# Will this change to a Trainium2 kernel pass its check?

The kernel runs 3 model parts in a row (bertl, olmo1, exaone) on the 8 cores of one Trainium2 chip. It is written with Tile and Bass and kept as a source tree under src/, which a build step joins into one file. The check builds it, runs it in the instruction-level simulator with the race detector on, and compares the outputs with a reference. The source before the change passes.

## The change

~~~diff
--- a/src/common/arena.py
+++ b/src/common/arena.py
@@ -5,7 +5,7 @@
 END = WORK + 78592
 SIZE = {BF: 2, F32: 4}
 CONSTANTS = {
-    "tab": (0, [128, 612], BF),
+    "tab": (0, [128, 560], BF),
     "ones_f": (1248, [128, 128], F32),
     "ones_h": (1760, [128, 2, 128], BF),
     "eps": (2272, [128, 2], F32),
@@ -24,7 +24,7 @@
     "one_col": (11168, [128, 1], F32),
 }
 BERTL = {
-    "tab_f": (53248, [128, 612], F32),
+    "tab_f": (53248, [128, 560], F32),
     "xb": (0, [128, 3, 1024], BF),
     "xo": (8704, [96, 1024], BF),
     "xt": (10752, [128, 8, 384], BF),
@@ -105,16 +105,16 @@
     "qf_sq": (48320, [128, 48], F32),
     "root3": (48512, [128, 2, 48], F32),
     "qr": (48896, [128, 5, 16], BF),
-    "qp": (49056, [128, 8, 4, 16], BF),
-    "stat3": (50688, [64, 8], F32),
-    "prod": (50816, [64, 4, 16], F32),
+    "qp": (49056, [128, 4, 2, 8, 4], BF),
+    "stat3": (50688, [128, 8], F32),
+    "prod": (51584, [64, 4, 8, 4], F32),
     "vn": (51072, [16, 64], BF),
     "d3e": (61440, [128, 8, 256], BF),
-    "p3": (65536, [64, 1024], BF),
-    "pt3": (67584, [128, 8, 64], BF),
-    "diag": (68608, [64, 16, 64], F32),
-    "mix3": (72704, [64, 64], F32),
-    "mix3e": (72960, [64, 4, 64], BF),
+    "p3": (65536, [128, 1024], BF),
+    "pt3": (67584, [128, 8, 128], BF),
+    "diag": (69632, [128, 4, 64], F32),
+    "mix3": (72704, [128, 64], F32),
+    "mix3e": (72960, [128, 4, 64], BF),
     "mt3": (73472, [128, 2, 16], BF),
     "sq3": (73536, [128, 16, 16], F32),
     "part3": (74560, [128, 16], F32),
@@ -128,8 +128,13 @@
     "gate3": (78336, [128, 4, 16], F32),
     "one_row": (67712, [1, 128], F32),
 }
-def share(k, a, b):
-    return k.span[a][0] < k.span[b][1] and k.span[b][0] < k.span[a][1]
+def kin(k, name):
+    found, todo = {name}, [name]
+    while todo:
+        lo, hi = k.span[todo.pop()]
+        todo += (new := {n for n, (a, b) in k.span.items() if a < hi and lo < b} - found)
+        found |= new
+    return found
 def place(k):
     nc = k.nc
     base = (nc.sbuf_base + 31) // 32 * 32
--- a/src/common/tables.py
+++ b/src/common/tables.py
@@ -1,12 +1,9 @@
 import numpy as np
 I = np.arange(128)
-HB = np.arange(64)
-def pair_columns():
-    a = np.zeros((128, 8, 16))
-    for j in range(8):
-        a[:64, j, 2 * j] = 1.0
-        a[64:, j, 2 * j + 1] = 1.0
-    return a.reshape(128, 128)
+D64 = np.arange(64)
+USED, SEQ, HEAD = I % 32 < 16, I // 32 * 4 + I % 32 // 4, I % 4
+def rows(table):
+    return table * USED[:, None]
 def rotation(width):
     a, half = np.zeros((128, 128)), width // 2
     for base in range(0, 128, width):
@@ -19,7 +16,7 @@
     d = np.arange(32)
     for which, lo in enumerate((0, 64, 0)):
         for base in (0, 64):
-            plain[lo + HB, which, base + HB] = 1.0
+            plain[lo + D64, which, base + D64] = 1.0
             rot[lo + d + 32, which, base + d] = -1.0
             rot[lo + d, which, base + d + 32] = 1.0
     return plain.reshape(128, 384), rot.reshape(128, 384)
@@ -28,10 +25,11 @@
     "causal": np.where(I[None, :] > I[:, None], -1e30, 0.0),
     "rot128": rotation(128),
     "sum16": I[:, None] % 16 == np.arange(16)[None, :],
-    "pair": pair_columns(),
-    "same_b": HB[:, None] % 16 == np.arange(16)[None, :],
-    "same_h": HB[:, None] // 16 == np.arange(4)[None, :],
-    "spread_b": np.arange(16)[:, None] == HB[None, :] % 16,
+    "pair": (2 * (np.arange(8) // 4)[None, :] + (I // 64)[:, None] == np.arange(8)[None, :] % 4),
+    "same_b": rows(SEQ[:, None] == np.arange(16)[None, :]),
+    "same_h": rows(HEAD[:, None] == np.arange(4)[None, :]),
+    "own": rows(SEQ[:, None] % 4 == np.arange(4)[None, :]),
+    "spread_b": rows(SEQ[:, None] == np.arange(16)[None, :]).T,
 }
 EXACT = {
     "mean64": (I[:, None] // 64 == I[None, :] // 64) / 64.0,
--- a/src/exaone/query.py
+++ b/src/exaone/query.py
@@ -1,7 +1,7 @@
 from src.common.banks import emptied, filled, work
 from src.common.exchange import ARRIVED, gather
 from src.common.norms import rsqrt
-from src.common.kit import ACT, ALU, EXP_LN, over_tiles
+from src.common.kit import ACT, ALU, EXP_LN
 from src.common.stream import fetched, rows_view, slot
 from src.exaone import plan
 from src.exaone.config import EPS
@@ -31,6 +31,8 @@
         mm = k.pe.matmul(k.bank[b][:16, :64], x[:, m, :], wkv[:, 1, m, :], start=m == 0, stop=m == 15)
     mm.then_inc(k.ready[b])
     b, r = work(u)
+    k.dve.memset(k.t["qp"][:, :, :, 4:, :], 0.0)
+    k.dve.memset(k.t["prod"][:, :, 4:, :], 0.0)
     k.dve.memset(k.t["qf"][:, 2], 0.0).then_inc(k.sem("e_qf"))
     k.dve.wait_ge(k.sem("e_qf"), 1)
     k.dve.wait_ge(*filled(k, work, u))
@@ -65,8 +67,10 @@
     k.dve.tensor_copy(qr[:, :4].rearrange("p (t h) b -> p h t b", h=2), ps[:, :4].rearrange("p (h t) b -> p h t b", h=2))
     k.dve.tensor_copy(qr[:, 4], ps[:, 4]).then_inc(k.free[b])
     k.dve.wait_ge(*emptied(k, work, base("rotate")))
-    pair = k.tab["pair"].rearrange("p (j b) -> p j b", j=8)
-    blocks = [128, 8, 4, 16]
-    k.dve.tensor_tensor(k.t["qp"][:], qr[:, :4].unsqueeze(1).to_broadcast(blocks), pair.unsqueeze(2).to_broadcast(blocks), ALU.mult).then_inc(k.sem("e_qp"))
-    k.dve.tensor_tensor(k.t["prod"][:], qr[:64, :4], over_tiles(qr[:64, 4], 4), ALU.mult).then_inc(k.sem("e_qp"))
+    grouped = qr[:, :4].rearrange("p h (g b) -> p g b h", g=4)
+    for jj in range(2):
+        mask = k.tab["pair"][:, jj * 4 : jj * 4 + 4].unsqueeze(1).unsqueeze(3).to_broadcast([128, 4, 4, 4])
+        k.dve.tensor_tensor(k.t["qp"][:, :, jj, :4, :], grouped, mask, ALU.mult).then_inc(k.sem("e_qp"))
+    key = qr[:64, 4].rearrange("p (g b) -> p g b", g=4).unsqueeze(3).to_broadcast([64, 4, 4, 4])
+    k.dve.tensor_tensor(k.t["prod"][:, :, :4, :], grouped[:64], key, ALU.mult).then_inc(k.sem("e_qp"))
 
--- a/src/exaone/softmax.py
+++ b/src/exaone/softmax.py
@@ -7,30 +7,32 @@
     return k.t["stat3"][:, c : c + 1]
 def score(k):
     u = base("score", ring=2)
-    k.pe.wait_ge(k.sem("e_qp"), 2)
+    k.pe.wait_ge(k.sem("e_qp"), 3)
     b, r = work(base("score"))
     k.pe.wait_ge(k.free[b], r)
-    k.pe.matmul(k.bank[b][:64, :1], k.t["prod"][:].rearrange("p h b -> p (h b)"), k.t["one_col"][:64, :], start=True, stop=True).then_inc(k.ready[b])
+    k.pe.matmul(k.bank[b][:, :1], k.t["prod"][:].rearrange("p g b h -> p (g b h)"), k.t["one_col"][:64, :], start=True, stop=True).then_inc(k.ready[b])
     for z in range(2):
         b, r = hold(u + z)
         k.pe.wait_ge(k.free[b], r)
-        for j in range(8):
-            mm = k.pe.matmul(k.bank[b][:64, :], k.t["qp"][:, j].rearrange("p h b -> p (h b)"), k.t["kt"][:, j, z * 512 : z * 512 + 512], start=j == 0, stop=j == 7)
+        for jj in range(2):
+            for g in range(4):
+                q = k.t["qp"][:, g, jj].rearrange("p b h -> p (b h)")
+                mm = k.pe.matmul(k.bank[b][32 * g : 32 * g + 32, :], q, k.t["kt"][:, 2 * g + jj, z * 512 : z * 512 + 512], start=jj == 0, stop=jj == 1)
         mm.then_inc(k.ready[b])
     new, rn = work(base("score"))
-    both = k.psum[:64, hold(u)[0] * 512 : hold(u)[0] * 512 + 1024]
+    both = k.psum[:, hold(u)[0] * 512 : hold(u)[0] * 512 + 1024]
     for z in range(2):
         k.dve.wait_ge(*filled(k, hold, u + z))
     k.dve.tensor_reduce(col(k, MAX), both, X, ALU.max).then_inc(k.sem("e_soft"))
     k.dve.wait_ge(k.sem("e_soft"), 1)
     k.dve.wait_ge(k.ready[new], rn + 1)
-    k.dve.tensor_scalar(col(k, BIAS), col(k, MAX), k.bank[new][:64, :1], -SCALE, ALU.max, ALU.mult).then_inc(k.sem("e_soft"))
+    k.dve.tensor_scalar(col(k, BIAS), col(k, MAX), k.bank[new][:, :1], -SCALE, ALU.max, ALU.mult).then_inc(k.sem("e_soft"))
     k.act.preload_act_table_set(EXP_LN)
     k.act.wait_ge(k.sem("e_soft"), 2)
     for z in range(2):
         b, r = hold(u + z)
-        k.act.activation(k.t["p3"][:, z * 512 : z * 512 + 512], k.bank[b][:64, :], ACT.Exp, bias=col(k, BIAS), scale=SCALE, accum_out=col(k, SUM0 + z)).then_inc(k.free[b])
-    k.act.activation(col(k, NEW), k.bank[new][:64, :1], ACT.Exp, bias=col(k, BIAS), scale=SCALE).then_inc(k.free[new])
+        k.act.activation(k.t["p3"][:, z * 512 : z * 512 + 512], k.bank[b], ACT.Exp, bias=col(k, BIAS), scale=SCALE, accum_out=col(k, SUM0 + z)).then_inc(k.free[b])
+    k.act.activation(col(k, NEW), k.bank[new][:, :1], ACT.Exp, bias=col(k, BIAS), scale=SCALE).then_inc(k.free[new])
     k.dve.wait_ge(*emptied(k, work, base("score")))
     k.dve.tensor_scalar(col(k, TOTAL), col(k, SUM0), col(k, SUM1), col(k, NEW), ALU.add, ALU.add).then_inc(k.sem("e_soft"))
     k.dve.wait_ge(k.sem("e_soft"), 3)
@@ -42,8 +44,8 @@
         k.pe.wait_ge(*emptied(k, hold, u + z))
     k.pe.wait_ge(k.free[b], r)
     for a in range(8):
-        last = k.pe.transpose(half_words(k, b)[:, a * 64 : a * 64 + 64], k.t["p3"][:, a * 128 : a * 128 + 128], k.tab["ident"][:64, :64])
+        last = k.pe.transpose(half_words(k, b)[:, a * 128 : a * 128 + 128], k.t["p3"][:, a * 128 : a * 128 + 128], k.tab["ident"])
     last.then_inc(k.ready[b])
     k.dve.wait_ge(k.ready[b], r + 1)
-    k.dve.tensor_copy(k.t["pt3"][:], half_words(k, b)[:, :512].rearrange("p (a c) -> p a c", a=8)).then_inc(k.free[b])
+    k.dve.tensor_copy(k.t["pt3"][:], half_words(k, b).rearrange("p (a c) -> p a c", a=8)).then_inc(k.free[b])
 
--- a/src/exaone/values.py
+++ b/src/exaone/values.py
@@ -1,45 +1,42 @@
-from src.common.banks import emptied, filled, hold, turn, work
+from src.common.banks import emptied, turn, work
 from src.common.kit import ALU, X, over_tiles, over_tokens
 from src.common.stream import fetched, slot
 from src.exaone import plan
 from src.exaone.softmax import INV, NEW, col
 from src.order import base
 def mix(k):
-    u = base("mix3", ring=2)
+    u = base("mix3")
     k.pe.wait_ge(*emptied(k, turn, base("weights", ring=1)))
     k.pe.wait_ge(*emptied(k, work, base("project") + 1))
-    b, r = work(base("mix3"))
+    b, r = work(u)
     k.pe.wait_ge(k.free[b], r)
-    k.pe.matmul(k.bank[b][:64, :64], k.tab["spread_b"][:16, :], k.t["vn"][:], start=True, stop=True).then_inc(k.ready[b])
+    k.pe.matmul(k.bank[b][:, :64], k.tab["spread_b"][:16, :], k.t["vn"][:], start=True, stop=True).then_inc(k.ready[b])
     for z in range(2):
         fetched(k, k.pe, plan.N_V + z)
-        v = slot(k, plan.N_V + z).rearrange("p (b a d) -> p b a d", b=8, a=8)
-        b, r = hold(u + z)
-        k.pe.wait_ge(k.free[b], r)
-        for a in range(8):
-            mm = k.pe.matmul(k.bank[b][:64, :], k.t["pt3"][:, a, :], v[:, :, a, :], start=a == 0, stop=a == 7)
-        mm.then_inc(k.ready[b])
-    diag, own = k.t["diag"], k.tab["same_b"][:64, :]
-    for z in range(2):
-        b, r = hold(u + z)
-        k.dve.wait_ge(*filled(k, hold, u + z))
-        k.dve.tensor_tensor(diag[:, 8 * z : 8 * z + 8], k.bank[b][:64, :].rearrange("p (b d) -> p b d", b=8), over_tokens(own[:, 8 * z : 8 * z + 8], 64), ALU.mult).then_inc(k.free[b])
-    for z in range(2):
-        k.dve.wait_ge(*emptied(k, hold, u + z))
-    k.dve.tensor_reduce(k.t["mix3"][:], diag[:].rearrange("p b d -> p d b"), X, ALU.add).then_inc(k.sem("e_mix"))
-    b, r = work(base("mix3"))
+    b, r = work(u + 1)
+    k.pe.wait_ge(k.free[b], r)
+    for a in range(8):
+        for g in range(4):
+            v = slot(k, plan.N_V + g // 2).rearrange("p (b a d) -> p b a d", b=8, a=8)[:, g % 2 * 4 : g % 2 * 4 + 4, a, :]
+            mm = k.pe.matmul(k.bank[b][32 * g : 32 * g + 32, :256], k.t["pt3"][:, a, 32 * g : 32 * g + 32], v, start=a == 0, stop=a == 7)
+    mm.then_inc(k.ready[b])
+    k.dve.wait_ge(k.ready[b], r + 1)
+    k.dve.tensor_tensor(k.t["diag"][:], k.bank[b][:, :256].rearrange("p (b d) -> p b d", b=4), over_tokens(k.tab["own"], 64), ALU.mult).then_inc(k.free[b])
+    k.dve.wait_ge(k.free[b], r + 1)
+    k.dve.tensor_reduce(k.t["mix3"][:], k.t["diag"][:].rearrange("p b d -> p d b"), X, ALU.add).then_inc(k.sem("e_mix"))
+    b, r = work(u)
     k.dve.wait_ge(k.sem("e_mix"), 1)
     k.dve.wait_ge(k.ready[b], r + 1)
-    k.dve.scalar_tensor_tensor(k.t["mix3"][:], k.bank[b][:64, :64], col(k, NEW), k.t["mix3"][:], ALU.mult, ALU.add).then_inc(k.free[b])
-    k.dve.wait_ge(*emptied(k, work, base("mix3")))
+    k.dve.scalar_tensor_tensor(k.t["mix3"][:], k.bank[b][:, :64], col(k, NEW), k.t["mix3"][:], ALU.mult, ALU.add).then_inc(k.free[b])
+    k.dve.wait_ge(k.free[b], r + 1)
     k.dve.wait_ge(k.sem("e_soft"), 4)
-    k.dve.scalar_tensor_tensor(k.t["mix3e"][:], over_tiles(k.t["mix3"][:], 4), col(k, INV), over_tokens(k.tab["same_h"][:64, :], 64), ALU.mult, ALU.mult).then_inc(k.sem("e_mix"))
+    k.dve.scalar_tensor_tensor(k.t["mix3e"][:], over_tiles(k.t["mix3"][:], 4), col(k, INV), over_tokens(k.tab["same_h"], 64), ALU.mult, ALU.mult).then_inc(k.sem("e_mix"))
 def mixed(k):
     b, r = work(base("mixed"))
     k.pe.wait_ge(k.sem("e_mix"), 2)
     k.pe.wait_ge(k.free[b], r)
     for z in range(2):
-        mm = k.pe.matmul(k.bank[b][:, z * 16 : z * 16 + 16], k.t["mix3e"][:, 2 * z : 2 * z + 2, :], k.tab["same_b"][:64, :], start=True, stop=True)
+        mm = k.pe.matmul(k.bank[b][:, z * 16 : z * 16 + 16], k.t["mix3e"][:, 2 * z : 2 * z + 2, :], k.tab["same_b"], start=True, stop=True)
     mm.then_inc(k.ready[b])
     k.dve.wait_ge(k.ready[b], r + 1)
     k.dve.tensor_copy(k.t["mt3"][:], k.bank[b][:, :32].rearrange("p (z b) -> p z b", z=2)).then_inc(k.free[b])
--- a/src/order.py
+++ b/src/order.py
@@ -21,7 +21,7 @@
 ORDER = MIDDLE + LAST
 USES = {"scores": (1, 0, 0), "weigh": (0, 0, 0), "turned": (0, 1, 0), "mix": (0, 0, 1), "op": (1, 0, 0), "sum": (1, 0, 0), "mean": (0, 0, 1), "scale": (0, 0, 1)}
 USES |= {"keys": (0, 1, 0), "gate": (1, 0, 0), "up": (0, 0, 0), "down": (1, 0, 0), "red": (1, 0, 0), "rows": (0, 2, 0), "hand_over": (0, 0, 0)}
-USES |= {"project": (2, 0, 0), "head_norm": (1, 0, 0), "rotate": (1, 0, 0), "score": (1, 0, 2), "weights": (0, 1, 0), "mix3": (1, 0, 2), "mixed": (1, 0, 0)}
+USES |= {"project": (2, 0, 0), "head_norm": (1, 0, 0), "rotate": (1, 0, 0), "score": (1, 0, 2), "weights": (0, 1, 0), "mix3": (2, 0, 0), "mixed": (1, 0, 0)}
 USES |= {"o3": (1, 0, 0), "x31": (1, 0, 0), "x31_norm": (1, 0, 0), "gu3": (1, 0, 0), "d3": (1, 0, 0), "fin": (1, 0, 0), "fin_norm": (1, 0, 0), "fin_rows": (0, 2, 0)}
 BASE = {}
 _at = (plan.W_END, plan.T_END, plan.L_END)
--- a/src/schedule.py
+++ b/src/schedule.py
@@ -59,8 +59,9 @@
     done = {(k.sem("r_y0"), AT_RANK0): [k.dram["y0"][:, :]], (k.sem("y0_own"), 16): [k.dram["y0"][:, :]], (k.sem("end"), 1): [k.psum[:]]}
     for t in range(4):
         done[k.sem(f"rows_own{t}"), 1] = [k.t[f"rows{t}"][:]]
+    kin = {n: arena.kin(k, n) for n in ends}
     for name, tensor in k.t.items():
-        end = ends.get(name) or next((ends[n] for n in ends if arena.share(k, n, name)), (k.sem("end"), 1))
+        end = ends.get(name) or next((ends[n] for n in kin if name in kin[n]), (k.sem("end"), 1))
         done.setdefault(end, []).append(tensor[:])
     return done
 def body(k, pid):
~~~

## Review

The diff moves or reshapes several tiles in src/common/arena.py (qp, prod, stat3, p3, pt3, diag, mix3) and replaces share with kin. Which tiles occupy the bytes 48000 to 78592 beside these, and in which dictionaries of the file are they listed?

~~~text
$ cat -n src/common/arena.py | sed -n '1,80p'
1	from src.common.kit import BF, F32
2	SLOTS, SLOT = 15, 8192
3	CONST, RING = 0, 11264
4	WORK = RING + SLOTS * SLOT
5	END = WORK + 78592
6	SIZE = {BF: 2, F32: 4}
7	CONSTANTS = {
8	    "tab": (0, [128, 612], BF),
9	    "ones_f": (1248, [128, 128], F32),
10	    "ones_h": (1760, [128, 2, 128], BF),
11	    "eps": (2272, [128, 2], F32),
12	    "b_vec": (2304, [128, 70], F32),
13	    "b_raw": (2656, [70, 128], BF),
14	    "scaled_bq": (2912, [128, 2], F32),
15	    "y0": (3072, [128, 8, 96], BF),
16	    "y0_rows": (4608, [96, 1024], BF),
17	    "trig": (6656, [128, 2, 512], BF),
18	    "o_vec": (8704, [128, 32], F32),
19	    "e_vec": (8832, [128, 32], F32),
20	    "e_gain": (8960, [128, 2], F32),
21	    "turn": (8992, [128, 3, 128], F32),
22	    "mean64": (10528, [128, 128], F32),
23	    "hid3": (11040, [128, 4, 16], BF),
24	    "one_col": (11168, [128, 1], F32),
25	}
26	BERTL = {
27	    "tab_f": (53248, [128, 612], F32),
28	    "xb": (0, [128, 3, 1024], BF),
29	    "xo": (8704, [96, 1024], BF),
30	    "xt": (10752, [128, 8, 384], BF),
31	    "xot": (16896, [128, 8, 96], BF),
32	    "q": (18432, [128, 2, 384], BF),
33	    "k": (19968, [128, 2, 384], BF),
34	    "v": (21504, [128, 3, 256], BF),
35	    "p": (23040, [128, 4, 384], BF),
36	    "pt0": (26112, [128, 2, 3, 384], BF),
37	    "pt1": (53248, [128, 2, 3, 384], BF),
38	    "stat": (30720, [128, 3, 12], F32),
39	    "mix": (30880, [128, 8, 2, 3, 16], BF),
40	    "mixr": (32416, [128, 8, 96], BF),
41	    "x1": (33952, [128, 8, 96], F32),
42	    "sq": (37024, [128, 8, 96], BF),
43	    "rstd": (38560, [128, 2, 96], F32),
44	    "h1": (39328, [128, 8, 96], BF),
45	    "x1n": (40864, [128, 8, 96], F32),
46	    "hid": (43936, [128, 2, 16, 96], BF),
47	    "h1_peer": (10752, [128, 8, 96], BF),
48	    "y_peer": (12288, [128, 8, 96], BF),
49	    "y_part": (68608, [128, 8, 96], BF),
50	    "y": (50080, [128, 8, 96], F32),
51	}
52	OLMO1 = {
53	    "nt": (0, [128, 8, 8, 64], BF),
54	    "nord": (8192, [128, 8, 512], BF),
55	    "ab": (16384, [128, 2, 2, 512], BF),
56	    "diag_g": (18432, [128, 16, 128], BF),
57	    "q2": (20480, [128, 2, 512], BF),
58	    "k2": (22528, [128, 2, 512], BF),
59	    "v2": (24576, [128, 4, 256], BF),
60	    "p2": (26624, [128, 4, 512], BF),
61	    "pt2": (30720, [128, 2, 1280], BF),
62	    "n0": (53248, [128, 8, 64], F32),
63	    "n0_sq": (55296, [128, 8, 64], BF),
64	    "nb": (56320, [128, 8, 64], BF),
65	    "root2": (50176, [128, 2, 64], F32),
66	    "o_raw": (57856, [32, 128], BF),
67	    "trig_raw": (58112, [128, 2, 4, 2, 64], BF),
68	    "fsum": (60416, [128, 2, 96], F32),
69	    "stat2": (50688, [128, 3, 8], F32),
70	    "part_o0": (16384, [128, 2048], BF),
71	    "part_o1": (8192, [128, 2048], BF),
72	    "recv_o0": (39936, [128, 2048], BF),
73	    "recv_o1": (44032, [128, 2048], BF),
74	    "recv_o2": (61440, [128, 2048], BF),
75	    "recv_o3": (65536, [128, 2048], BF),
76	    "ht0": (0, [128, 8, 16, 32], BF),
77	    "ht1": (8192, [128, 8, 16, 32], BF),
78	    "hid2": (16384, [128, 8, 256], BF),
79	    "gate": (20480, [128, 2, 256], F32),
80	    "recv": (22528, [128, 2, 2048], BF),
~~~

These lines give offsets in bytes per partition and list OLMO1 tiles such as root2 at 50176, stat2 at 50688 and recv_o2 at 61440. Reading on in the same file: which tiles lie beside qp, prod, vn, p3, pt3, diag and mix3, and how does place turn them into spans?

~~~text
$ cat -n src/common/arena.py | sed -n '81,160p'
81	    "part": (30720, [128, 2048], BF),
82	    "x2": (35840, [128, 16, 64], F32),
83	    "c2": (53248, [128, 2, 16, 32], F32),
84	    "sq2": (57344, [128, 2, 16, 32], BF),
85	    "hb": (59392, [128, 2, 16, 32], BF),
86	    "mix2": (48128, [128, 2, 512], BF),
87	    "y1t": (51200, [128, 4, 16, 16], BF),
88	    "rows0": (53248, [128, 2048], BF),
89	    "rows1": (57344, [128, 2048], BF),
90	    "rows2": (0, [128, 2048], BF),
91	    "rows3": (4096, [128, 2048], BF),
92	    "kt": (61440, [128, 8, 1024], BF),
93	    "ones_g": (77824, [128, 128], F32),
94	}
95	EXAONE = {
96	    "dup": (61440, [128, 2, 3, 128], F32),
97	    "cs_raw": (64512, [1, 2, 32], BF),
98	    "cs": (64640, [1, 2, 128], F32),
99	    "e_raw": (65664, [32, 128], BF),
100	    "gain_raw": (65920, [2, 2, 64], BF),
101	    "turn_sin": (66176, [128, 3, 128], F32),
102	    "x3e": (39936, [128, 8, 256], BF),
103	    "o3e": (44032, [128, 8, 256], BF),
104	    "qf": (48128, [128, 3, 16], F32),
105	    "qf_sq": (48320, [128, 48], F32),
106	    "root3": (48512, [128, 2, 48], F32),
107	    "qr": (48896, [128, 5, 16], BF),
108	    "qp": (49056, [128, 8, 4, 16], BF),
109	    "stat3": (50688, [64, 8], F32),
110	    "prod": (50816, [64, 4, 16], F32),
111	    "vn": (51072, [16, 64], BF),
112	    "d3e": (61440, [128, 8, 256], BF),
113	    "p3": (65536, [64, 1024], BF),
114	    "pt3": (67584, [128, 8, 64], BF),
115	    "diag": (68608, [64, 16, 64], F32),
116	    "mix3": (72704, [64, 64], F32),
117	    "mix3e": (72960, [64, 4, 64], BF),
118	    "mt3": (73472, [128, 2, 16], BF),
119	    "sq3": (73536, [128, 16, 16], F32),
120	    "part3": (74560, [128, 16], F32),
121	    "t3": (74624, [128, 16, 16], F32),
122	    "x31": (75648, [128, 16, 16], F32),
123	    "x31b": (76672, [128, 16, 16], BF),
124	    "o3m": (77184, [128, 256], BF),
125	    "d3m": (65536, [128, 256], BF),
126	    "y2": (66048, [128, 16, 16], BF),
127	    "y2_rows": (68608, [16, 2048], BF),
128	    "gate3": (78336, [128, 4, 16], F32),
129	    "one_row": (67712, [1, 128], F32),
130	}
131	def share(k, a, b):
132	    return k.span[a][0] < k.span[b][1] and k.span[b][0] < k.span[a][1]
133	def place(k):
134	    nc = k.nc
135	    base = (nc.sbuf_base + 31) // 32 * 32
136	    slab = nc.alloc_sbuf_tensor("slab", [128, END // 4], F32)
137	    areas = [(CONST, RING, CONSTANTS), (WORK, END, BERTL), (WORK, END, OLMO1), (WORK, END, EXAONE)]
138	    areas.append((RING, WORK, {f"slot{i}": (i * SLOT, [128, SLOT // 2], BF) for i in range(SLOTS)}))
139	    for start, end, plan in areas:
140	        for name, (at, shape, dtype) in plan.items():
141	            size = SIZE[dtype]
142	            for n in shape[1:]:
143	                size *= n
144	            assert start + at + size <= end, name
145	            k.span[name] = (start + at, start + at + size)
146	            k.t[name] = nc.alloc_sbuf_tensor_at(name, shape, dtype, offset=base + start + at)
~~~

The lines show that prod, moved to 51584 with 512 bytes, overlaps y1t (51200 to 53248) in the OLMO1 plan, and qp at 49056 lies over mix2 (48128 to 50176); both now take a memset early in query.py. The diff also puts kin in schedule.py. What order of stages and what end semaphores does schedule.py give?

~~~text
$ cat -n src/schedule.py | sed -n '1,80p'
1	from concourse import mybir
2	from src.bertl import attention as b_attention
3	from src.bertl import ffn as b_ffn
4	from src.bertl import loads as b_loads
5	from src.bertl import norm_a as b_norm_a
6	from src.bertl import norm_m as b_norm_m
7	from src.bertl import oproj as b_oproj
8	from src.bertl import plan as b_plan
9	from src.bertl import qkv as b_qkv
10	from src.bertl import rows as b_rows
11	from src.bertl import turn_x as b_turn_x
12	from src.bertl.config import OWN, PEER, VEC_ROWS
13	from src.bertl.config import VECTORS as B_VECTORS
14	from src.bertl.config import tensors as b_tensors
15	from src.common import arena, banks, constants, stream
16	from src.common.exchange import ARRIVED, AT_RANK0, SENT, rows_sent
17	from src.common.kit import BF, CORES, Kit
18	from src.exaone import ffn as e_ffn
19	from src.exaone import final as e_final
20	from src.exaone import keys as e_keys
21	from src.exaone import loads as e_loads
22	from src.exaone import project_out as e_out
23	from src.exaone import query as e_query
24	from src.exaone import setup as e_setup
25	from src.exaone import softmax as e_softmax
26	from src.exaone import values as e_values
27	from src.olmo1 import attention as o_attention
28	from src.olmo1 import down as o_down
29	from src.olmo1 import fold as o_fold
30	from src.olmo1 import gate_up as o_gate_up
31	from src.olmo1 import handoff as o_handoff
32	from src.olmo1 import loads as o_loads
33	from src.olmo1 import norm_m as o_norm_m
34	from src.olmo1 import oproj as o_oproj
35	from src.olmo1 import plan as o_plan
36	from src.olmo1 import qkv as o_qkv
37	from src.olmo1 import reduce as o_reduce
38	from src.olmo1 import trig as o_trig
39	from src.olmo1.config import tensors as o_tensors
40	from src.order import ORDER
41	def run(tc, ins, outs):
42	    k = Kit(tc, ins, outs)
43	    nc = tc.nc
44	    arena.place(k)
45	    banks.place(k)
46	    pid = k.sp.partition_id()
47	    k.dram["y0"] = nc.dram_tensor("y0_rows_dram", [768, 1024], BF)
48	    with tc.tile_critical(name="layers", done=finished(k)):
49	        body(k, pid)
50	    for arm in tc.SwitchCoreId([mybir.EngineType.SP], n=128):
51	        if arm.logical % CORES == 0:
52	            nc.sync.dma_start(out=outs[0][:, :], in_=k.dram["y0"][:, :])
53	            for t in range(4):
54	                if t == 3:
55	                    nc.sync.dma_start(out=outs[2][:, :], in_=k.t["y2_rows"][:])
56	                nc.sync.dma_start(out=outs[1][t * 128 : t * 128 + 128, :], in_=k.t[f"rows{t}"][:])
57	def finished(k):
58	    ends = {f"rows{t}": (k.sem(f"r_y1_{t}"), AT_RANK0) for t in range(4)} | {"y2_rows": (k.sem("y2_done"), 1)}
59	    done = {(k.sem("r_y0"), AT_RANK0): [k.dram["y0"][:, :]], (k.sem("y0_own"), 16): [k.dram["y0"][:, :]], (k.sem("end"), 1): [k.psum[:]]}
60	    for t in range(4):
61	        done[k.sem(f"rows_own{t}"), 1] = [k.t[f"rows{t}"][:]]
62	    for name, tensor in k.t.items():
63	        end = ends.get(name) or next((ends[n] for n in ends if arena.share(k, n, name)), (k.sem("end"), 1))
64	        done.setdefault(end, []).append(tensor[:])
65	    return done
66	def body(k, pid):
67	    constants.fetch(k)
68	    constants.fetch_rows(k, k.act, k.t["b_raw"], [b_tensors(k)[n] for n in B_VECTORS], "b_vec_in")
69	    k.pool.wait_ge(k.sem("full1"), 32)
70	    constants.fetch_rows(k, k.pool, k.t["o_raw"], [o_tensors(k)[n] for n in ("g_a", "g_m")], "o_vec_in")
71	    o_loads.fetch_small(k)
72	    e_loads.fetch_small(k)
73	    loads = b_loads.weight_loads(k) + o_loads.weight_loads(k, e_loads.keys(k)) + e_loads.weight_loads(k)
74	    stream_loads(k, loads, pid)
75	    bertl(k)
76	    olmo1(k)
77	    for step in ORDER:
78	        STEPS[step[0]](k, *step[1:])
79	    end(k)
80	def stream_loads(k, loads, pid):
~~~

The diff changes USES for mix3 in src/order.py to two work banks and no hold banks, and prod and qp now receive memsets in the project stage. In which order do the stages run, and where does project stand against the last users of y1t and mix2?

~~~text
$ cat -n src/order.py | sed -n '1,50p'
1	from src.olmo1 import plan
2	def attention():
3	    ops = [("op", t, n) for t in range(2) for n in range(4)]
4	    out = []
5	    for i in range(13):
6	        out += [("scores", i)] * (i < 8) + [("weigh", i - 1)] * (1 <= i < 9) + [("turned", i - 3)] * (3 <= i < 11)
7	        if i == 8:
8	            out += [("mix", 0, 0), ("mix", 0, 1)]
9	        out += ops[2 * (i - 9) : 2 * (i - 8)] if i > 8 else []
10	    return out + [("mix", 1, 0), ("mix", 1, 1)]
11	def ops(t):
12	    return [("op", t, n) for n in range(4)]
13	MIDDLE = attention() + ops(2) + ops(3) + [("sum", 0), ("sum", 1), ("mean", 0), ("scale", 0)]
14	MIDDLE += [("sum", 2), ("sum", 3), ("mean", 1), ("keys", 0), ("keys", 1), ("scale", 1), ("keys", 2), ("keys", 3)]
15	G = [[(z, 1, i) for z in ("gate", "up")] for i in range(8)]
16	D = [[("down", t, n) for n in range(4)] for t in range(4)]
17	LAST = [(z, 0, i) for i in range(8) for z in ("gate", "up")] + D[0] + D[1] + [("red", 0), ("hand_over",), *G[0], ("rows", 0), *G[1], G[2][0]]
18	LAST += [("project",), G[2][1], ("head_norm",), G[3][0], ("rotate",), G[3][1], ("score",), G[4][0], ("red", 1), G[4][1], ("weights",), ("rows", 1), ("mix3",)]
19	LAST += [*G[5], ("mixed",), ("o3",), *G[6], *G[7], D[2][0], ("x31",), D[2][1], ("x31_norm",), *D[2][2:], ("gu3",), D[3][0], ("d3",), *D[3][1:]]
20	LAST += [("red", 2), ("rows", 2), ("fin",), ("fin_norm",), ("red", 3), ("rows", 3), ("fin_rows",)]
21	ORDER = MIDDLE + LAST
22	USES = {"scores": (1, 0, 0), "weigh": (0, 0, 0), "turned": (0, 1, 0), "mix": (0, 0, 1), "op": (1, 0, 0), "sum": (1, 0, 0), "mean": (0, 0, 1), "scale": (0, 0, 1)}
23	USES |= {"keys": (0, 1, 0), "gate": (1, 0, 0), "up": (0, 0, 0), "down": (1, 0, 0), "red": (1, 0, 0), "rows": (0, 2, 0), "hand_over": (0, 0, 0)}
24	USES |= {"project": (2, 0, 0), "head_norm": (1, 0, 0), "rotate": (1, 0, 0), "score": (1, 0, 2), "weights": (0, 1, 0), "mix3": (1, 0, 2), "mixed": (1, 0, 0)}
25	USES |= {"o3": (1, 0, 0), "x31": (1, 0, 0), "x31_norm": (1, 0, 0), "gu3": (1, 0, 0), "d3": (1, 0, 0), "fin": (1, 0, 0), "fin_norm": (1, 0, 0), "fin_rows": (0, 2, 0)}
26	BASE = {}
27	_at = (plan.W_END, plan.T_END, plan.L_END)
28	for _step in ORDER:
29	    BASE[_step] = _at
30	    _at = tuple(x + y for x, y in zip(_at, USES[_step[0]]))
31	def base(*step, ring=0):
32	    return BASE[step][ring]
~~~

The order is red 0, hand_over, rows 0, project, then score, red 1, weights, rows 1, mix3, and schedule.py shows that done maps a semaphore count to tiles. Since prod (51584 to 52096) lies in y1t, which lines of src/ write or read y1t, mix2, prod and qp, and which semaphore lines are tied to them?

~~~text
$ grep -rnE '"(y1t|mix2|prod|qp|root2|stat2)"|e_qp|e_qf|e_mix|"y"\]' src
src/olmo1/norm_m.py:16:    c, root = k.t["c2"][:, half], k.t["root2"]
src/olmo1/reduce.py:14:    k.dve.tensor_tensor(k.t["y1t"][:, t], ps, k.t["x2"][:, :, t * 16 : t * 16 + 16], ALU.add).then_inc(k.free[b])
src/olmo1/reduce.py:26:            last = k.pe.transpose(half_words(k, b)[:16, m * 128 : m * 128 + 128], k.t["y1t"][:, t, 8 * z + m, :], k.tab["ident"])
src/olmo1/handoff.py:8:    y0, n0, root = k.t["y0"][:, :, 32:96], k.t["n0"], k.t["root2"]
src/olmo1/attention.py:18:    k.dve.tensor_reduce(k.t["stat2"][:, 0, u : u + 1], ps[:, :n], X, ALU.max, negate=True).then_inc(k.sem("o_max"))
src/olmo1/attention.py:22:    stat = k.t["stat2"]
src/olmo1/attention.py:25:    n, stat = u // 2 * 128 + 128, k.t["stat2"]
src/olmo1/attention.py:59:    k.act.copy(k.t["mix2"][:, j, half * 256 : half * 256 + 256], k.bank[b][:, :256]).then_inc(k.free[b])
src/olmo1/oproj.py:16:        mm = k.pe.matmul(k.bank[b], k.t["mix2"][:, j, t * 128 : t * 128 + 128], w[:, j, n * 512 : n * 512 + 512], start=j == 0, stop=j == 1)
src/bertl/norm_m.py:7:    y, root, vec = k.t["y"], k.t["rstd"], k.t["b_vec"]
src/bertl/ffn.py:74:        op = k.dve.scalar_tensor_tensor(k.t["y"][:, m, :], k.bank[b][:, m % 4 * TOK : m % 4 * TOK + TOK], k.t["b_vec"][:, BD + m : BD + m + 1],
src/bertl/ffn.py:80:            norms.add_tiles(k, k.t["y"][:, m - 3 : m + 1, :], k.t["fsum"][:, m // 4, :])
src/common/arena.py:65:    "root2": (50176, [128, 2, 64], F32),
src/common/arena.py:69:    "stat2": (50688, [128, 3, 8], F32),
src/common/arena.py:86:    "mix2": (48128, [128, 2, 512], BF),
src/common/arena.py:87:    "y1t": (51200, [128, 4, 16, 16], BF),
src/common/arena.py:108:    "qp": (49056, [128, 8, 4, 16], BF),
src/common/arena.py:110:    "prod": (50816, [64, 4, 16], F32),
src/exaone/query.py:11:    gather(k, k.t["x3e"][:], k.t["y1t"][:, 0].rearrange("p m c -> p (m c)"), "r_e_x", "R p f -> S p R f")
src/exaone/query.py:34:    k.dve.memset(k.t["qf"][:, 2], 0.0).then_inc(k.sem("e_qf"))
src/exaone/query.py:35:    k.dve.wait_ge(k.sem("e_qf"), 1)
src/exaone/query.py:53:    k.dve.tensor_tensor(qf, qf, root[:, 1], ALU.mult).then_inc(k.sem("e_qf"))
src/exaone/query.py:58:    k.pe.wait_ge(k.sem("e_qf"), 2)
src/exaone/query.py:70:    k.dve.tensor_tensor(k.t["qp"][:], qr[:, :4].unsqueeze(1).to_broadcast(blocks), pair.unsqueeze(2).to_broadcast(blocks), ALU.mult).then_inc(k.sem("e_qp"))
src/exaone/query.py:71:    k.dve.tensor_tensor(k.t["prod"][:], qr[:64, :4], over_tiles(qr[:64, 4], 4), ALU.mult).then_inc(k.sem("e_qp"))
src/exaone/values.py:29:    k.dve.tensor_reduce(k.t["mix3"][:], diag[:].rearrange("p b d -> p d b"), X, ALU.add).then_inc(k.sem("e_mix"))
src/exaone/values.py:31:    k.dve.wait_ge(k.sem("e_mix"), 1)
src/exaone/values.py:36:    k.dve.scalar_tensor_tensor(k.t["mix3e"][:], over_tiles(k.t["mix3"][:], 4), col(k, INV), over_tokens(k.tab["same_h"][:64, :], 64), ALU.mult, ALU.mult).then_inc(k.sem("e_mix"))
src/exaone/values.py:39:    k.pe.wait_ge(k.sem("e_mix"), 2)
src/exaone/softmax.py:10:    k.pe.wait_ge(k.sem("e_qp"), 2)
src/exaone/softmax.py:13:    k.pe.matmul(k.bank[b][:64, :1], k.t["prod"][:].rearrange("p h b -> p (h b)"), k.t["one_col"][:64, :], start=True, stop=True).then_inc(k.ready[b])
src/exaone/softmax.py:18:            mm = k.pe.matmul(k.bank[b][:64, :], k.t["qp"][:, j].rearrange("p h b -> p (h b)"), k.t["kt"][:, j, z * 512 : z * 512 + 512], start=j == 0, stop=j == 7)
~~~

With the order red 0, rows 0, project, score, red 1 known and y1t in question, the red step is bound through o_reduce in schedule.py. In src/olmo1/reduce.py, which engine writes y1t at which part, after which waits, and does anything there wait on the score stage?

~~~text
$ cat -n src/olmo1/reduce.py | sed -n '1,60p'
1	from src.common.banks import emptied, filled, half_words, turn, work
2	from src.common.exchange import ARRIVED, give_credit, to_rank0
3	from src.common.kit import ALU
4	from src.order import base
5	def run(k, t):
6	    b, r = work(base("red", t))
7	    k.pe.wait_ge(k.sem(f"r_o_part{t}"), ARRIVED)
8	    k.pe.wait_ge(k.free[b], r)
9	    for m in range(16):
10	        mm = k.pe.matmul(k.bank[b][:, m * 16 : m * 16 + 16], k.t["recv"][:, t % 2, m * 128 : m * 128 + 128], k.tab["sum16"], start=True, stop=True)
11	    mm.then_inc(k.ready[b])
12	    k.dve.wait_ge(k.ready[b], r + 1)
13	    ps = k.bank[b][:, :256].rearrange("p (m c) -> p m c", m=16)
14	    k.dve.tensor_tensor(k.t["y1t"][:, t], ps, k.t["x2"][:, :, t * 16 : t * 16 + 16], ALU.add).then_inc(k.free[b])
15	    if t < 2:
16	        k.pool.wait_ge(*filled(k, work, base("red", t)))
17	        give_credit(k, f"r_o_credit{t}")
18	def rows(k, t):
19	    k.pe.wait_ge(*emptied(k, work, base("red", t)))
20	    dst = k.t[f"rows{t}"][:16, :]
21	    for z in range(2):
22	        u = base("rows", t, ring=1) + z
23	        b, r = turn(u)
24	        k.pe.wait_ge(k.free[b], r)
25	        for m in range(8):
26	            last = k.pe.transpose(half_words(k, b)[:16, m * 128 : m * 128 + 128], k.t["y1t"][:, t, 8 * z + m, :], k.tab["ident"])
27	        last.then_inc(k.ready[b])
28	        engine = (k.act, k.dve)[z]
29	        engine.wait_ge(*filled(k, turn, u))
30	        out, src = dst[:, z * 1024 : z * 1024 + 1024], half_words(k, b)[:16, :]
31	        copy = k.act.copy(out, src) if z == 0 else k.dve.tensor_copy(out, src)
32	        copy.then_inc(k.free[b])
33	        k.pool.wait_ge(*emptied(k, turn, u))
34	    k.pool.sem_inc(k.sem(f"rows_own{t}"), 1)
35	    to_rank0(k, lambda rank: k.t[f"rows{t}"][16 * rank : 16 * rank + 16, :], dst, f"r_y1_{t}")
~~~

The order list puts rows 0 ahead of project, with *G[1] and G[2][0] between them; the new memsets stand in project. In src/exaone/query.py, what stands ahead of the memsets on the DVE, and does a wait there cover the readers of mix2 and of y1t?

~~~text
$ cat -n src/exaone/query.py | sed -n '1,72p'
1	from src.common.banks import emptied, filled, work
2	from src.common.exchange import ARRIVED, gather
3	from src.common.norms import rsqrt
4	from src.common.kit import ACT, ALU, EXP_LN, over_tiles
5	from src.common.stream import fetched, rows_view, slot
6	from src.exaone import plan
7	from src.exaone.config import EPS
8	from src.order import base
9	def hand_over(k):
10	    k.pool.wait_ge(*emptied(k, work, base("red", 0)))
11	    gather(k, k.t["x3e"][:], k.t["y1t"][:, 0].rearrange("p m c -> p (m c)"), "r_e_x", "R p f -> S p R f")
12	def rows_in(k):
13	    return k.t["x3e"][:, 0].rearrange("p (m b) -> p m b", m=16)
14	def project(k):
15	    x, u = rows_in(k), base("project")
16	    wq, wkv = rows_view(slot(k, plan.N_Q), 16, 256), slot(k, plan.N_KV)[:, :2048].rearrange("p (z m n) -> p z m n", z=2, m=16)
17	    k.pe.wait_ge(k.sem("r_e_x"), ARRIVED)
18	    fetched(k, k.pe, plan.N_Q)
19	    fetched(k, k.pe, plan.N_KV)
20	    b, r = work(u)
21	    k.pe.wait_ge(k.free[b], r)
22	    for h in range(3):
23	        out = k.bank[b][:, h * 16 : h * 16 + 16] if h < 2 else k.bank[b][:64, 32:48]
24	        for m in range(16):
25	            w = wq[:, m, h * 128 : h * 128 + 128] if h < 2 else wkv[:, 0, m, :]
26	            mm = k.pe.matmul(out, w, x[:, m, :], start=m == 0, stop=m == 15)
27	    mm.then_inc(k.ready[b])
28	    b, r = work(u + 1)
29	    k.pe.wait_ge(k.free[b], r)
30	    for m in range(16):
31	        mm = k.pe.matmul(k.bank[b][:16, :64], x[:, m, :], wkv[:, 1, m, :], start=m == 0, stop=m == 15)
32	    mm.then_inc(k.ready[b])
33	    b, r = work(u)
34	    k.dve.memset(k.t["qf"][:, 2], 0.0).then_inc(k.sem("e_qf"))
35	    k.dve.wait_ge(k.sem("e_qf"), 1)
36	    k.dve.wait_ge(*filled(k, work, u))
37	    k.dve.tensor_copy(k.t["qf"][:, :2].rearrange("p h b -> p (h b)"), k.bank[b][:, :32])
38	    k.dve.tensor_copy(k.t["qf"][:64, 2], k.bank[b][:64, 32:48]).then_inc(k.free[b])
39	    b, r = work(u + 1)
40	    k.act.wait_ge(*filled(k, work, u + 1))
41	    k.act.copy(k.t["vn"][:], k.bank[b][:16, :64]).then_inc(k.free[b])
42	def head_norm(k):
43	    qf, root = k.t["qf"][:].rearrange("p h b -> p (h b)"), k.t["root3"]
44	    b, r = work(base("head_norm"))
45	    k.act.wait_ge(*emptied(k, work, base("project")))
46	    k.act.activation(k.t["qf_sq"][:], qf, ACT.Square).then_inc(k.sem("e_sq"))
47	    k.pe.wait_ge(k.sem("e_sq"), 1)
48	    k.pe.wait_ge(k.free[b], r)
49	    k.pe.matmul(k.bank[b][:, :48], k.t["mean64"][:], k.t["qf_sq"][:], start=True, stop=True).then_inc(k.ready[b])
50	    k.act.preload_act_table_set(EXP_LN)
51	    rsqrt(k, k.bank[b][:, :48], root[:, 0], root[:, 1], k.t["eps"][:, EPS : EPS + 1], (k.ready[b], r + 1), k.free[b], (k.free[b], r + 1), k.sem("e_root"))
52	    k.dve.wait_ge(k.sem("e_root"), 1)
53	    k.dve.tensor_tensor(qf, qf, root[:, 1], ALU.mult).then_inc(k.sem("e_qf"))
54	def rotate(k):
55	    b, r = work(base("rotate"))
56	    ps = k.bank[b][:, :80].rearrange("p (h b) -> p h b", h=5)
57	    k.pe.wait_ge(k.sem("e_turn"), 7)
58	    k.pe.wait_ge(k.sem("e_qf"), 2)
59	    k.pe.wait_ge(k.free[b], r)
60	    for par in range(2):
61	        k.pe.matmul(ps[:, 2 * par : 2 * par + 2, :], k.t["turn"][:, par, :], k.t["qf"][:, :2], start=True, stop=True)
62	    k.pe.matmul(ps[:, 4, :], k.t["turn"][:, 2, :], k.t["qf"][:, 2], start=True, stop=True).then_inc(k.ready[b])
63	    k.dve.wait_ge(k.ready[b], r + 1)
64	    qr = k.t["qr"]
65	    k.dve.tensor_copy(qr[:, :4].rearrange("p (t h) b -> p h t b", h=2), ps[:, :4].rearrange("p (h t) b -> p h t b", h=2))
66	    k.dve.tensor_copy(qr[:, 4], ps[:, 4]).then_inc(k.free[b])
67	    k.dve.wait_ge(*emptied(k, work, base("rotate")))
68	    pair = k.tab["pair"].rearrange("p (j b) -> p j b", j=8)
69	    blocks = [128, 8, 4, 16]
70	    k.dve.tensor_tensor(k.t["qp"][:], qr[:, :4].unsqueeze(1).to_broadcast(blocks), pair.unsqueeze(2).to_broadcast(blocks), ALU.mult).then_inc(k.sem("e_qp"))
71	    k.dve.tensor_tensor(k.t["prod"][:], qr[:64, :4], over_tiles(qr[:64, 4], 4), ALU.mult).then_inc(k.sem("e_qp"))
~~~

reduce.py shows y1t[:, 0] written by the DVE at line 14, and query.py line 11 shows gather sending it; the memset of prod g=0 covers 51648 to 51712, inside its 51200 to 51712. PE rows reads are covered by the DVE wait of line 29. In exchange.py, which queue does gather use, and what says its read has ended?

~~~text
$ grep -rnE . src/common/exchange.py
1:from concourse.replica_groups import get_cc_xor_peer_info
2:from src.common.kit import CORES, GROUPS
3:ARRIVED = 16
4:CREDIT = 16
5:SENT = 16 * 4
6:def route(logical):
7:    rank = logical % CORES
8:    return get_cc_xor_peer_info(logical, rank) if rank else None
9:AT_RANK0 = sum(route(r).peer_dma_mask.bit_count() for r in range(1, CORES))
10:def to_rank0(k, place, src, arrival):
11:    for arm in k.pool.switch_core_id(n=128):
12:        peer = route(arm.logical)
13:        if peer:
14:            k.pool.remote_dma(place(arm.logical % CORES), src, remote_sem=k.sem(arrival), local_sem=k.sem("rows_sent"), pid=peer.peer_pid,
15:                              routing_id=peer.peer_routing_id, dma_engine_mask=peer.peer_dma_mask)
16:            k.pool.sem_inc(k.sem(arrival), AT_RANK0)
17:PAIR = 16
18:def to_peer(k, out, src, arrival):
19:    for arm in k.pool.switch_core_id(n=128):
20:        peer = get_cc_xor_peer_info(arm.logical, 1)
21:        assert peer.peer_dma_mask.bit_count() == PAIR
22:        k.pool.remote_dma(out, src, remote_sem=k.sem(arrival), local_sem=k.sem("pair_sent"), pid=peer.peer_pid, routing_id=peer.peer_routing_id,
23:                          dma_engine_mask=peer.peer_dma_mask)
24:def rows_sent(k, sends):
25:    for arm in k.pool.switch_core_id(n=128):
26:        peer = route(arm.logical)
27:        if peer:
28:            k.pool.wait_ge(k.sem("rows_sent"), sends * peer.peer_dma_mask.bit_count())
29:def scatter(k, out, src, arrival, pattern, first=False, sent="sent"):
30:    return k.pool.remote_dma_broadcast_einops(out, src, remote_sem=k.sem(arrival), local_sem=k.sem(sent), rearrange=pattern,
31:                                              bir_kernel_barrier=GROUPS if first else None)
32:def gather(k, out, src, arrival, pattern, sent="sent"):
33:    return k.pool.remote_dma_broadcast_einops(out, src, remote_sem=k.sem(arrival), local_sem=k.sem(sent), repeat=pattern)
34:def give_credit(k, credit):
35:    return k.pool.remote_sem_update_broadcast(k.sem(credit), k.sem("credits_out"), replica_group_size=8)
~~~

Besides the gather, the path of the DVE from hand_over to the memset of project passes the gate steps and rows 0. Which lines of src/ send or wait on r_e_x, SENT, ARRIVED or gather, so that a DVE wait after the read of y1t[:, 0] could exist?

~~~text
$ grep -rnE 'r_e_x|SENT|ARRIVED|gather\(|dve\.wait_ge\(k\.sem|_sent' src
src/olmo1/norm_m.py:3:from src.common.exchange import ARRIVED, gather
src/olmo1/norm_m.py:19:    k.dve.wait_ge(k.sem("squared"), plan.NTH + 2 + half)
src/olmo1/norm_m.py:21:    k.dve.wait_ge(k.sem("rooted"), plan.NTH + 2 + half)
src/olmo1/norm_m.py:22:    k.dve.wait_ge(k.sem("o_normed"), half + 1)
src/olmo1/norm_m.py:25:    k.pool.wait_ge(*((k.sem("o_mid_sent3"), 16) if half == 0 else (k.sem("r_o_h0"), ARRIVED)))
src/olmo1/norm_m.py:26:    gather(k, k.t[f"ht{half}"][:].rearrange("p s m c -> p s (m c)"), k.t["hb"][:, half].rearrange("p m c -> p (m c)"), f"r_o_h{half}", "R p f -> S p R f")
src/olmo1/down.py:2:from src.common.exchange import CREDIT, SENT, scatter
src/olmo1/down.py:20:        engine.wait_ge(k.sem(f"o_sent{t - 1}"), 16)
src/olmo1/down.py:30:        k.pool.wait_ge(k.sem("sent"), SENT)
src/olmo1/down.py:33:    scatter(k, k.t["recv"][:, t % 2, :], k.t["part"][:], f"r_o_part{t}", "R (S c) f -> S (R c) f", sent=f"o_sent{t}")
src/olmo1/reduce.py:2:from src.common.exchange import ARRIVED, give_credit, to_rank0
src/olmo1/reduce.py:7:    k.pe.wait_ge(k.sem(f"r_o_part{t}"), ARRIVED)
src/olmo1/handoff.py:18:    k.dve.wait_ge(k.sem("rooted"), plan.NTH + 1)
src/olmo1/handoff.py:21:    gather(k, k.t["nt"][:].rearrange("p s m c -> p s (m c)"), k.t["nb"][:].rearrange("p m c -> p (m c)"), "r_o_n", "R p f -> S p R f")
src/olmo1/attention.py:28:    k.dve.wait_ge(k.sem("o_inv"), u + 1)
src/olmo1/qkv.py:2:from src.common.exchange import ARRIVED
src/olmo1/qkv.py:14:    k.pe.wait_ge(k.sem("r_o_n"), ARRIVED)
src/olmo1/qkv.py:17:    k.dve.wait_ge(k.sem("r_o_n"), ARRIVED)
src/olmo1/gate_up.py:2:from src.common.exchange import ARRIVED
src/olmo1/gate_up.py:11:        k.pe.wait_ge(k.sem(f"r_o_h{half}"), ARRIVED)
src/olmo1/gate_up.py:31:        k.dve.wait_ge(k.sem("o_mid_sent2"), 16)
src/olmo1/gate_up.py:32:    k.dve.wait_ge(k.sem("o_gate"), n + 1)
src/olmo1/oproj.py:2:from src.common.exchange import ARRIVED, scatter
src/olmo1/oproj.py:21:        engine.wait_ge(k.sem(f"o_mid_sent{t - 2}"), 16)
src/olmo1/oproj.py:30:    scatter(k, k.t[f"recv_o{t}"][:], k.t[f"part_o{t % 2}"][:], f"r_o_mid{t}", "R (S c) f -> S (R c) f", sent=f"o_mid_sent{t}")
src/olmo1/oproj.py:33:    k.pe.wait_ge(k.sem(f"r_o_mid{t}"), ARRIVED)
src/bertl/norm_m.py:12:    k.dve.wait_ge(k.sem("rooted"), 2)
src/bertl/norm_m.py:15:    k.dve.wait_ge(k.sem("b_normed"), 2)
src/bertl/norm_a.py:11:    k.dve.wait_ge(k.sem("rooted"), 1)
src/bertl/norm_a.py:14:    k.dve.wait_ge(k.sem("b_normed"), 1)
src/bertl/rows.py:3:from src.common.exchange import ARRIVED, to_rank0
src/bertl/rows.py:17:    k.pool.wait_ge(k.sem("r_o_n"), ARRIVED)
src/bertl/attention.py:59:            k.dve.wait_ge(k.sem("b_inv"), u + 1)
src/bertl/ffn.py:65:    k.dve.wait_ge(k.sem("b_x1n"), 8)
src/bertl/ffn.py:66:    k.dve.wait_ge(k.sem("r_b_y"), PAIR)
src/bertl/ffn.py:69:    k.dve.wait_ge(k.sem("b_x1n"), 9)
src/bertl/ffn.py:78:            k.dve.wait_ge(k.sem("b_y"), m - m // 4)
src/bertl/oproj.py:5:from src.common.exchange import ARRIVED, scatter
src/bertl/oproj.py:22:            k.pe.wait_ge(k.sem("r_b_mix"), ARRIVED)
src/schedule.py:16:from src.common.exchange import ARRIVED, AT_RANK0, SENT, rows_sent
(74 lines in all)
~~~

gather runs on the Pool queue with local semaphore sent, and the printed part shows a wait for sent at src/olmo1/down.py line 30, by the Pool. That grep was cut at 40 of 74 lines. The gate steps stand between hand_over and project in the order list. In src/olmo1/gate_up.py, does any DVE or PE wait follow the end of that gather?

~~~text
$ cat -n src/olmo1/gate_up.py | sed -n '1,50p'
1	from src.common.banks import emptied, work
2	from src.common.exchange import ARRIVED
3	from src.common.kit import ACT, ALU
4	from src.common.stream import fetched, rows_view, slot
5	from src.olmo1 import plan
6	from src.order import base
7	def gate(k, half, i):
8	    b, r = work(base("gate", half, i))
9	    k.pe.wait_ge(k.free[b], r)
10	    if i == 0:
11	        k.pe.wait_ge(k.sem(f"r_o_h{half}"), ARRIVED)
12	    project(k, half, i, 0, k.bank[b])
13	def project(k, half, i, z, ps):
14	    x = k.t[f"ht{half}"][:].rearrange("p s m (t c) -> p m t s c", t=2)
15	    n = plan.N_GU + i // 2 * 2 + z
16	    fetched(k, k.pe, n)
17	    w = rows_view(slot(k, n), 16, 256)
18	    for m in range(16):
19	        mm = k.pe.matmul(ps[:, z * 256 : z * 256 + 256], w[:, m, i % 2 * 128 : i % 2 * 128 + 128], x[:, m], start=m == 0, stop=m == 15)
20	    return mm
21	def up(k, half, i):
22	    b, r = work(base("gate", half, i))
23	    ps = k.bank[b]
24	    project(k, half, i, 1, ps).then_inc(k.ready[b])
25	    n = half * 8 + i
26	    k.act.wait_ge(k.ready[b], r + 1)
27	    if n >= 2:
28	        k.act.wait_ge(*emptied(k, work, base("gate", (n - 2) // 8, (n - 2) % 8)))
29	    k.act.activation(k.t["gate"][:, n % 2, :], ps[:, :256], ACT.Silu).then_inc(k.sem("o_gate"))
30	    if n == 0:
31	        k.dve.wait_ge(k.sem("o_mid_sent2"), 16)
32	    k.dve.wait_ge(k.sem("o_gate"), n + 1)
33	    k.dve.tensor_tensor(k.t["hid2"][:, i, :], k.t["gate"][:, n % 2, :], ps[:, 256:], ALU.mult).then_inc(k.free[b])
~~~

In gate_up.py the DVE waits for o_mid_sent2, an earlier send, and for o_gate, so nothing there follows the gather of y1t[:, 0]. From local_sem in exchange.py and the 32-row matmul outputs of the diff: what do the docs say on the end of a remote DMA's read and on such outputs?

~~~text
$ grep -rnE '[Rr]ace detect|local_sem|tile_position|32-row|base partition|partition 96|quadrant|start=True' docs
(library or docs, not printed)
~~~

The docs pointed to docs/trainium-docs/engines/06-advanced-details.md line 154: a start clears the written bits of a bank by 32-partition quadrant, so the strips g do not clear one another; they did not say when a remote read ends. Which lines of the whole of src/ wait on sent, the semaphore of the gather, or on r_e_x?

~~~text
$ grep -rnE '"sent"|\bSENT\b|r_e_x|hand_over|e_ffn_sent|e_sent' src
src/olmo1/down.py:2:from src.common.exchange import CREDIT, SENT, scatter
src/olmo1/down.py:30:        k.pool.wait_ge(k.sem("sent"), SENT)
src/schedule.py:16:from src.common.exchange import ARRIVED, AT_RANK0, SENT, rows_sent
src/schedule.py:120:STEPS |= {"hand_over": e_query.hand_over, "project": e_query.project, "head_norm": e_query.head_norm, "rotate": e_query.rotate}
src/schedule.py:125:    k.pool.wait_ge(k.sem("sent"), SENT + 16 * 3)
src/common/exchange.py:5:SENT = 16 * 4
src/common/exchange.py:29:def scatter(k, out, src, arrival, pattern, first=False, sent="sent"):
src/common/exchange.py:32:def gather(k, out, src, arrival, pattern, sent="sent"):
src/order.py:17:LAST = [(z, 0, i) for i in range(8) for z in ("gate", "up")] + D[0] + D[1] + [("red", 0), ("hand_over",), *G[0], ("rows", 0), *G[1], G[2][0]]
src/order.py:23:USES |= {"keys": (0, 1, 0), "gate": (1, 0, 0), "up": (0, 0, 0), "down": (1, 0, 0), "red": (1, 0, 0), "rows": (0, 2, 0), "hand_over": (0, 0, 0)}
src/exaone/query.py:9:def hand_over(k):
src/exaone/query.py:11:    gather(k, k.t["x3e"][:], k.t["y1t"][:, 0].rearrange("p m c -> p (m c)"), "r_e_x", "R p f -> S p R f")
src/exaone/query.py:17:    k.pe.wait_ge(k.sem("r_e_x"), ARRIVED)
~~~

The grep over src/ shows two waits on sent, both by the Pool (src/olmo1/down.py:30 and src/schedule.py:125), and one wait on r_e_x, by the PE (src/exaone/query.py:17). No DVE wait on either was listed. With that, does the memset of prod race with the gather that reads y1t[:, 0]?

## Verdict

1. The change moves prod from 50816 to 51584, 512 bytes long, ending at 52096. y1t begins at 51200 (src/common/arena.py:87); its part 0 has 16*16*2 = 512 bytes and ends at 51712. The old prod ended at 51072, below y1t.
2. hand_over sends y1t[:, 0] by a Pool gather (src/exaone/query.py:11) with semaphore sent. The new memset in project writes columns 4 to 7 of prod; for g=0 that is 51648 to 51712, inside the source.
3. The memset runs on the DVE ahead of its wait for the project bank. Waits on sent are on the Pool (src/olmo1/down.py:30, src/schedule.py:125); r_e_x is awaited by the PE. The gate steps' DVE waits (src/olmo1/gate_up.py:31-32) do not cover the gather.
4. Rows 0 reads y1t on the PE; the DVE waits for those transposes (src/olmo1/reduce.py:29), so that reader is closed. Red 1 writes part 1 after the PE's prod matmul, through ready (line 12): closed.
5. PSUM strips: a start clears by bank and quadrant, so the strips are separate. e_qp gets 2+1 = 3 increments for a wait of 3: closed. The bank ring, the slot release after values and kin were not read to the end and stay open.
6. Heaviest is step 3: an unordered write over a DMA source, likely reported as a data race.

Forecast: data race.

## The check

~~~text
tile_stack_bertl_olmo1_exaone.py: 47 modules, 1812 lines
E   concourse.bass_interp.WorkerRaceCondition: Worker process crashed during simulation: 1 (exit code 1), 2 (exit code 1), 3 (exit code 1), 4 (exit code 1), 5 (exit code 1), 6 (exit code 1), 8 (exit code 1)
E   Worker 1 raised bass_rust.RaceCondition: Single-core race (core 0)
E   WRITE(timed_kernel/prod_190) without proper synchronization with prior op READ(timed_kernel/y1t_169) that updates sent to 80, but this WRITE only waited on sent >= 64. The prior op reads the source of core 0's remote-DMA group 13: 1 of 8 directions arrived; core 0 semaphore 199: arrival value 2, this WRITE is ordered after 0 (semaphore values counted in increments since the start of the program).
E   Prior Instruction I-3935 :  PL RemoteDMABroadcastHostgenTriggerAnt wait:S[free0]>=29 out=[dt.bfloat16@timed_kernel/x3e_182_set:[[2048, 128], [1, 2048]]] in=[dt.bfloat16@timed_kernel/y1t_169_set:[[1024, 128], [1, 256]]] contiguous_bytes=512 remote_sem=199 remote_sem_name=r_e_x local_sem_update=SyncUpdate(sync_type='semaphore', id=161, ant_name='sent', update_mode='sem-add-imm', update_value=16, update_reg=None) src_stride_d=0 src_stride_i=262144 src_stride_j=0 dst_stride_s=512 dst_stride_i=262144 dst_stride_j=0 dim_i=128 dim_j=1 dst_shared=False cce=0 cce_dtype=0 replica_group_size=8 port_peer_only=False  layer=timed_kernel
E   Current Instruction I-4485 : DVE Memset out=[dt.float32@timed_kernel/prod_190_set+16:[[128, 64], [32, 4], [1, 16]]] mode=Const constant=0  layer=timed_kernel
E   Prior READ AP: PhysicalAccessPattern(ap=[[1024, 128], [1, 256]], offset=0, dtype=dt.bfloat16, dynamic_ap_info=None, memref='timed_kernel/y1t_169', memsetref='timed_kernel/y1t_169_set', shape_register=None, bass_ap=None)
E   Current WRITE AP: PhysicalAccessPattern(ap=[[128, 64], [32, 4], [1, 16]], offset=16, dtype=dt.float32, dynamic_ap_info=None, memref='timed_kernel/prod_190', memsetref='timed_kernel/prod_190_set', shape_register=None, bass_ap=None)
E   Shadow view of prior READ:1808
E   Shadow view of current WRITE:1861
E   Prior Instruction Traceback:
E     File "test_sim_stack_bertl_olmo1_exaone.py", line 1161, in test_tile_stack_bertl_olmo1_exaone
E       _rtest()
E     File "test_sim_stack_bertl_olmo1_exaone.py", line 867, in test_tile_stack_bertl_olmo1_exaone
E       _ret = tile_stack_bertl_olmo1_exaone_kernel(tc, ins, outs)
E     File "src/main.py:6, in tile_stack_bertl_olmo1_exaone_kernel
E       schedule__run(tc, ins, outs)
E     File "src/schedule.py:49, in schedule__run
E       schedule__body(k, pid)
E     File "src/schedule.py:79, in schedule__body
E       schedule__STEPS[step[0]](k, *step[1:])
E     File "src/exaone/query.py:11, in exaone_query__hand_over
E       common_exchange__gather(k, k.t["x3e"][:], k.t["y1t"][:, 0].rearrange("p m c -> p (m c)"), "r_e_x", "R p f -> S p R f")
E     File "src/common/exchange.py:33, in common_exchange__gather
E       return k.pool.remote_dma_broadcast_einops(out, src, remote_sem=k.sem(arrival), local_sem=k.sem(sent), repeat=pattern)
E     File "concourse/bass.py", line 830, in remote_dma_broadcast_einops
E   Current Instruction Traceback:
E     File "test_sim_stack_bertl_olmo1_exaone.py", line 1161, in test_tile_stack_bertl_olmo1_exaone
E       _rtest()
E     File "test_sim_stack_bertl_olmo1_exaone.py", line 867, in test_tile_stack_bertl_olmo1_exaone
E       _ret = tile_stack_bertl_olmo1_exaone_kernel(tc, ins, outs)
E     File "src/main.py:6, in tile_stack_bertl_olmo1_exaone_kernel
E       schedule__run(tc, ins, outs)
E     File "src/schedule.py:49, in schedule__run
E       schedule__body(k, pid)
E     File "src/schedule.py:79, in schedule__body
E       schedule__STEPS[step[0]](k, *step[1:])
E     File "src/exaone/query.py:35, in exaone_query__project
E       k.dve.memset(k.t["prod"][:, :, 4:, :], 0.0)
E   caused by RuntimeError: in instruction I-4485: OpDebugInfo(OpDebugInfoData { op_name: None, tensorizer_id: None, filename: Some("tile_stack_bertl_olmo1_exaone.py"), lineno: Some(946), bass_funcname: Some("exaone_query__project"), kernel_name: Some("test_tile_stack_bertl_olmo1_exaone:timed_kernel"), 
E   (The other workers' errors are in this exception's `raised`, and on stderr.)
1 failed
~~~

## Finding the cause

The message answers yes: the memset of prod at query.py:35 is ordered only after sent 64, while the gather of y1t[:, 0] brings sent to 80. New qp ends at 49568 and leaves 49568 to 50080 inside mix2 free of EXAONE tiles. Before a patch, which lines of src/ turn banks by mix3?

~~~text
$ grep -rnE 'mix3|"score"|hold\b|"weights"|N_V\b' src
src/olmo1/norm_m.py:2:from src.common.banks import emptied, hold, work
src/olmo1/norm_m.py:18:    norms.deviation(k, c, k.t["sq2"][:, half], root, k.t["ones_h"][:, 1, :], k.t["eps"][:, EPS : EPS + 1], 16, 32, u, plan.NTH + 1 + half, emptied(k, hold, u_mean))
src/olmo1/handoff.py:2:from src.common.banks import emptied, hold
src/olmo1/handoff.py:11:    b, r = hold(plan.L_NORM)
src/olmo1/handoff.py:17:    norms.deviation(k, n0[:], k.t["n0_sq"][:], root, ones, k.t["eps"][:, EPS : EPS + 1], 8, TOK, plan.L_NORM + 1, plan.NTH, emptied(k, hold, plan.L_NORM))
src/olmo1/attention.py:1:from src.common.banks import emptied, filled, half_words, hold, turn, work
src/olmo1/attention.py:48:    b, r = hold(base("mix", half, j, ring=2))
src/olmo1/oproj.py:1:from src.common.banks import emptied, hold, work
src/olmo1/oproj.py:12:            k.pe.wait_ge(*emptied(k, hold, base("mix", t // 2, j, ring=2)))
src/bertl/norm_m.py:4:from src.common.banks import emptied, hold
src/bertl/norm_m.py:11:    norms.deviation(k, y[:], k.t["sq"][:], root, k.t["ones_h"][:, 0, :], k.t["eps"][:, EPS : EPS + 1], 8, TOK, plan.L_NORM_M + 1, 1, emptied(k, hold, plan.L_NORM_M))
src/bertl/norm_a.py:4:from src.common.banks import emptied, hold
src/bertl/norm_a.py:10:    norms.deviation(k, x1[:], k.t["sq"][:], root, k.t["ones_h"][:, 0, :], k.t["eps"][:, EPS : EPS + 1], 8, TOK, plan.L_NORM_A + 1, 0, emptied(k, hold, plan.L_NORM_A), warm=6)
src/bertl/plan.py:21:N_QK, N_V, N_O, N_UP, N_DOWN = 0, 1, 2, 4, 8
src/bertl/attention.py:3:from src.common.banks import emptied, filled, hold, turn, work
src/bertl/attention.py:40:    b, r = hold(plan.L_MIX + j)
src/bertl/attention.py:81:    b, r = hold(plan.L_MIX + j)
src/bertl/ffn.py:4:from src.common.banks import emptied, hold, keep_warm, turn, work
src/bertl/ffn.py:37:    ring, u = ((hold, plan.L_DOWN), (turn, plan.T_DOWN))[who]
src/bertl/ffn.py:71:        b, r = hold(plan.L_DOWN + m // 4)
src/bertl/loads.py:4:from src.common.banks import filled, hold, work
src/bertl/loads.py:12:    v, src = rows_view(slot(k, plan.N_V), 8, 256), w["w_v"].rearrange("(p m) n -> p m n", p=128)
src/bertl/loads.py:19:        out.append(block(k, plan.N_DOWN + q, w["w_down"][q * 512 : q * 512 + 512, :], 4, 1024, filled(k, hold, plan.L_DOWN + 1)))
src/bertl/qkv.py:24:    xt, wv = k.t["xt"], rows_view(slot(k, plan.N_V), 8, 256)
src/bertl/qkv.py:25:    fetched(k, k.pe, plan.N_V)
src/bertl/oproj.py:4:from src.common.banks import emptied, hold, keep_warm, work
src/bertl/oproj.py:10:        b, r = hold(plan.L_MIX + j)
src/schedule.py:122:STEPS |= {"score": e_softmax.score, "weights": e_softmax.weights, "mix3": e_values.mix, "mixed": e_values.mixed}
src/common/arena.py:116:    "mix3": (72704, [128, 64], F32),
src/common/arena.py:117:    "mix3e": (72960, [128, 4, 64], BF),
src/common/banks.py:7:def hold(u):
src/common/norms.py:1:from src.common.banks import emptied, filled, hold, keep_warm
src/common/norms.py:6:    b, r = hold(u)
src/common/norms.py:13:    b, r = hold(u)
src/common/norms.py:14:    k.dve.wait_ge(*filled(k, hold, u))
src/common/norms.py:19:    b, r = hold(u)
src/common/norms.py:27:    rsqrt(k, ps, root[:, 0, :tok], root[:, 1, :tok], eps, filled(k, hold, u), k.free[b], emptied(k, hold, u), k.sem("rooted"))
src/order.py:18:LAST += [("project",), G[2][1], ("head_norm",), G[3][0], ("rotate",), G[3][1], ("score",), G[4][0], ("red", 1), G[4][1], ("weights",), ("rows", 1), ("mix3",)]
src/order.py:24:USES |= {"project": (2, 0, 0), "head_norm": (1, 0, 0), "rotate": (1, 0, 0), "score": (1, 0, 2), "weights": (0, 1, 0), "mix3": (2, 0, 0), "mixed": (1, 0, 0)}
src/exaone/values.py:8:    u = base("mix3")
(62 lines in all)
~~~

The line for mix2 at arena.py:86 and its users at src/olmo1/attention.py:59 and oproj.py:16 were printed before. The candidate place 49568 lies over mix2 alone of the printed OLMO1 tiles, so what do the lines of oproj.py show of the PE reads of mix2 and the waits after them?

~~~text
$ grep -rnE . src/olmo1/oproj.py
1:from src.common.banks import emptied, hold, work
2:from src.common.exchange import ARRIVED, scatter
3:from src.common.kit import ALU
4:from src.common.stream import fetched, rows_view, slot
5:from src.olmo1 import plan
6:from src.order import base
7:def run(k, t, n):
8:    b, r = work(base("op", t, n))
9:    if n == 0:
10:        fetched(k, k.pe, plan.N_O)
11:        for j in range(2):
12:            k.pe.wait_ge(*emptied(k, hold, base("mix", t // 2, j, ring=2)))
13:    k.pe.wait_ge(k.free[b], r)
14:    w = rows_view(slot(k, plan.N_O), 2, 2048)
15:    for j in range(2):
16:        mm = k.pe.matmul(k.bank[b], k.t["mix2"][:, j, t * 128 : t * 128 + 128], w[:, j, n * 512 : n * 512 + 512], start=j == 0, stop=j == 1)
17:    mm.then_inc(k.ready[b])
18:    engine = (k.act, k.dve, k.act, k.act)[n]
19:    engine.wait_ge(k.ready[b], r + 1)
20:    if t >= 2 and n < 2:
21:        engine.wait_ge(k.sem(f"o_mid_sent{t - 2}"), 16)
22:    dst = k.t[f"part_o{t % 2}"][:, n * 512 : n * 512 + 512]
23:    copy = k.act.copy(dst, k.bank[b]) if n != 1 else k.dve.tensor_copy(dst, k.bank[b])
24:    copy.then_inc(k.free[b])
25:    if n == 3:
26:        send(k, t)
27:def send(k, t):
28:    for n in range(4):
29:        k.pool.wait_ge(*emptied(k, work, base("op", t, n)))
30:    scatter(k, k.t[f"recv_o{t}"][:], k.t[f"part_o{t % 2}"][:], f"r_o_mid{t}", "R (S c) f -> S (R c) f", sent=f"o_mid_sent{t}")
31:def add_up(k, t):
32:    b, r = work(base("sum", t))
33:    k.pe.wait_ge(k.sem(f"r_o_mid{t}"), ARRIVED)
34:    k.pe.wait_ge(k.free[b], r)
35:    for m in range(16):
36:        mm = k.pe.matmul(k.bank[b][:, m * 16 : m * 16 + 16], k.t[f"recv_o{t}"][:, m * 128 : m * 128 + 128], k.tab["sum16"], start=True, stop=True)
37:    mm.then_inc(k.ready[b])
38:    k.dve.wait_ge(k.ready[b], r + 1)
39:    ps = k.bank[b][:, :256].rearrange("p (z m c) -> p z m c", z=2, m=8)
40:    res = k.t["y0"][:, :, 32 + t * 16 : 48 + t * 16].unsqueeze(1).to_broadcast([128, 2, 8, 16])
(41 lines in all)
~~~

The changed kin feeds finished in src/schedule.py, and the end waits of that file stand near line 125. What do the lines from 80 on show of slot loads and the end semaphores?

~~~text
$ cat -n src/schedule.py | sed -n '78,140p'
78	    for step in ORDER:
79	        STEPS[step[0]](k, *step[1:])
80	    end(k)
81	def stream_loads(k, loads, pid):
82	    b_loads.fetch_block_rows(k, pid)
83	    stream.issue(k, loads, 0, 2)
84	    b_loads.fetch_own_rows(k, pid)
85	    stream.issue(k, loads, 2, 8)
86	    for arrival, first, last in (("r_b_mix", 8, 21), ("r_o_n", 21, 26), ("r_o_h1", 26, len(loads))):
87	        k.sp.wait_ge(k.sem(arrival), ARRIVED)
88	        stream.issue(k, loads, first, last)
89	def bertl(k):
90	    constants.make(k)
91	    b_turn_x.block_positions(k)
92	    b_qkv.project_qk(k)
93	    constants.to_columns(k, k.t["b_raw"], k.t["b_vec"], VEC_ROWS, "b_vec_in", 160, b_plan.T_VEC)
94	    b_qkv.project_v(k)
95	    b_qkv.copy_out(k)
96	    b_turn_x.own_positions(k)
97	    b_attention.run(k)
98	    b_oproj.exchange(k)
99	    constants.to_columns(k, k.t["o_raw"], k.t["o_vec"], 32, "o_vec_in", 32, o_plan.T_VEC)
100	    o_trig.run(k)
101	    e_setup.run(k)
102	    b_oproj.run(k)
103	    b_norm_a.run(k)
104	    o_fold.diagonals(k)
105	    for who in (OWN, PEER):
106	        b_ffn.up(k, who)
107	    for who in (PEER, OWN):
108	        b_ffn.down(k, who)
109	    for j in range(4, 8):
110	        e_keys.early(k, j)
111	    b_norm_m.run(k)
112	def olmo1(k):
113	    o_handoff.run(k)
114	    b_rows.run(k)
115	    o_fold.run(k)
116	    o_qkv.run(k)
117	    b_rows.send(k)
118	STEPS = {"scores": o_attention.scores, "weigh": o_attention.weigh, "turned": o_attention.turned, "mix": o_attention.mix, "op": o_oproj.run}
119	STEPS |= {"sum": o_oproj.add_up, "mean": o_norm_m.mean, "scale": o_norm_m.scale, "keys": e_keys.run}
120	STEPS |= {"gate": o_gate_up.gate, "up": o_gate_up.up, "down": o_down.run, "red": o_reduce.run, "rows": o_reduce.rows}
121	STEPS |= {"hand_over": e_query.hand_over, "project": e_query.project, "head_norm": e_query.head_norm, "rotate": e_query.rotate}
122	STEPS |= {"score": e_softmax.score, "weights": e_softmax.weights, "mix3": e_values.mix, "mixed": e_values.mixed}
123	STEPS |= {"o3": e_out.attention_part, "x31": e_out.sum_attention, "x31_norm": e_out.after_attention, "gu3": e_ffn.run}
124	STEPS |= {"d3": e_out.ffn_part, "fin": e_out.sum_ffn, "fin_norm": e_final.run, "fin_rows": e_final.rows}
125	def end(k):
126	    k.pool.wait_ge(k.sem("sent"), SENT + 16 * 3)
127	    k.pool.wait_ge(k.sem("credits_out"), 32)
128	    for t in range(4):
129	        k.pool.wait_ge(k.sem(f"o_mid_sent{t}"), 16)
130	        k.pool.wait_ge(k.sem(f"o_sent{t}"), 16)
131	    k.pool.wait_ge(k.sem("pair_sent"), 32)
132	    rows_sent(k, 5)
133	    k.pool.sem_inc(k.sem("end"), 1)
~~~

schedule.py shows that slot loads are issued from lists built by e_loads.weight_loads and that end waits for sent. oproj.py shows mix2 read by the PE ahead of the ready the later DVE waits build on. In src/exaone, which lines wait on a bank?

~~~text
$ grep -rnE 'block\(k|base\(|emptied|filled|N_[A-Z]+ *=|N_[A-Z0-9, _N]+ =' src/exaone
src/exaone/query.py:1:from src.common.banks import emptied, filled, work
src/exaone/query.py:10:    k.pool.wait_ge(*emptied(k, work, base("red", 0)))
src/exaone/query.py:15:    x, u = rows_in(k), base("project")
src/exaone/query.py:38:    k.dve.wait_ge(*filled(k, work, u))
src/exaone/query.py:42:    k.act.wait_ge(*filled(k, work, u + 1))
src/exaone/query.py:46:    b, r = work(base("head_norm"))
src/exaone/query.py:47:    k.act.wait_ge(*emptied(k, work, base("project")))
src/exaone/query.py:57:    b, r = work(base("rotate"))
src/exaone/query.py:69:    k.dve.wait_ge(*emptied(k, work, base("rotate")))
src/exaone/final.py:1:from src.common.banks import emptied, half_words, turn
src/exaone/final.py:13:        u = base("fin_rows", ring=1) + z
src/exaone/final.py:25:        k.pool.wait_ge(*emptied(k, turn, base("fin_rows", ring=1) + z))
src/exaone/values.py:1:from src.common.banks import emptied, turn, work
src/exaone/values.py:8:    u = base("mix3")
src/exaone/values.py:9:    k.pe.wait_ge(*emptied(k, turn, base("weights", ring=1)))
src/exaone/values.py:10:    k.pe.wait_ge(*emptied(k, work, base("project") + 1))
src/exaone/values.py:35:    b, r = work(base("mixed"))
src/exaone/project_out.py:1:from src.common.banks import emptied, filled, work
src/exaone/project_out.py:11:    u = base(step)
src/exaone/project_out.py:23:    k.pool.wait_ge(*emptied(k, work, u))
src/exaone/project_out.py:26:    k.pe.wait_ge(*emptied(k, work, base("mixed")))
src/exaone/project_out.py:29:    k.pe.wait_ge(*emptied(k, work, base("gu3")))
src/exaone/project_out.py:32:    u = base(step)
src/exaone/project_out.py:45:    u = base(step)
src/exaone/project_out.py:48:    u2 = base(step + "_norm")
src/exaone/project_out.py:53:    rsqrt(k, k.bank[b2][:, :16], root[:, 0, :16], root[:, 1, :16], k.t["eps"][:, EPS : EPS + 1], filled(k, work, u2), k.free[b2], emptied(k, work, u2), k.sem("e_root"))
src/exaone/project_out.py:56:    k.dve.wait_ge(*emptied(k, work, u))
src/exaone/setup.py:1:from src.common.banks import emptied, filled, half_words, turn, work
src/exaone/setup.py:28:    k.dve.wait_ge(*filled(k, work, plan.W_TRIG))
src/exaone/setup.py:31:    k.dve.wait_ge(*emptied(k, work, plan.W_TRIG))
src/exaone/setup.py:34:    k.dve.wait_ge(*emptied(k, turn, plan.T_VEC))
src/exaone/plan.py:5:N_Q = before.N_END
src/exaone/plan.py:6:N_KV = N_Q + 1
src/exaone/plan.py:7:N_V = N_KV + 1
src/exaone/plan.py:8:N_O = N_V + 2
src/exaone/plan.py:9:N_GU = N_O + 1
src/exaone/plan.py:10:N_DOWN = N_GU + 4
src/exaone/plan.py:11:N_END = N_DOWN + 2
src/exaone/ffn.py:7:    b, r = work(base("gu3"))
src/exaone/loads.py:2:from src.common.banks import filled, turn
(56 lines in all)
~~~

The banks file was named in the first grep of this section at src/common/banks.py line 7 through hold. How many banks does each ring hold, what do emptied and filled count, and can the second work bank of mix3 be awaited before its last user has been issued?

~~~text
$ grep -rnE . src/common/banks.py
1:from src.common.kit import BF, F32
2:WORK, TURN, HOLD = (0, 1, 2, 3), (4, 5), (6, 7)
3:def work(u):
4:    return WORK[u % 4], u // 4
5:def turn(u):
6:    return TURN[u % 2], u // 2
7:def hold(u):
8:    return HOLD[u % 2], u // 2
9:def place(k):
10:    k.psum = k.nc.alloc_psum_tensor("psum", [128, 4096], F32)
11:    k.bank = [k.psum[:, b * 512 : b * 512 + 512] for b in range(8)]
12:    k.ready = [k.sem(f"ready{b}") for b in range(8)]
13:    k.free = [k.sem(f"free{b}") for b in range(8)]
14:def half_words(k, b):
15:    return k.bank[b].bitcast(BF)
16:def keep_warm(k, b, n):
17:    for _ in range(n):
18:        k.pe.matmul(k.bank[b], k.tab["ident"], k.t["tab"][:, :512], start=True, stop=True)
19:def filled(k, ring, u):
20:    b, r = ring(u)
21:    return k.ready[b], r + 1
22:def emptied(k, ring, u):
23:    b, r = ring(u)
24:    return k.free[b], r + 1
~~~

banks.py gives a work ring of four banks, so the second bank of mix3 follows score, which precedes it in order; the exaone grep was cut and loads.py stays unread beyond its imports. The race itself comes from the address of prod. Does prod at 49568, straight behind the smaller qp, cure it?

The message names the DVE Memset of prod as a write against the gather's read of y1t: the gather brings sent to 80, while the memset is ordered only after 64. The change placed prod at 51584 in src/common/arena.py, inside y1t (51200 to 53248), and added the memset in project of src/exaone/query.py; for g=0 it writes 51648 to 51712, the end of y1t[:, 0], which hand_over is still sending. No printed DVE wait covers sent past 64. The new qp holds 4*2*8*4*2 = 512 bytes from 49056, so 49568 to 50080 is free of EXAONE tiles. It lies in mix2 (48128 to 50176), read by the PE in src/olmo1/oproj.py:16 before red 0, whose ready the DVE awaits.

~~~diff
--- a/src/common/arena.py
+++ b/src/common/arena.py
@@ -107,7 +107,7 @@
     "qr": (48896, [128, 5, 16], BF),
     "qp": (49056, [128, 4, 2, 8, 4], BF),
     "stat3": (50688, [128, 8], F32),
-    "prod": (51584, [64, 4, 8, 4], F32),
+    "prod": (49568, [64, 4, 8, 4], F32),
     "vn": (51072, [16, 64], BF),
     "d3e": (61440, [128, 8, 256], BF),
     "p3": (65536, [128, 1024], BF),
~~~

The check likely passes: prod no longer touches y1t, and the DVE's wait on ready in red 0 orders the memset after the PE reads of mix2. What remains uncertain is the part of the change that the race kept from running, above all the matmuls of softmax.py and values.py.

~~~text
tile_stack_bertl_olmo1_exaone.py: 47 modules, 1812 lines
Relative error of output 0 in the simulator: 3.034e-03
Relative error of output 1 in the simulator: 5.762e-03
Relative error of output 2 in the simulator: 8.779e-03
1 passed
~~~

## Why

The change moved prod in src/common/arena.py to 51584, inside y1t (51200 to 53248), and added a DVE memset of prod to project in src/exaone/query.py. For g=0 that memset covers 51648 to 51712, the end of y1t[:, 0], which hand_over sends by a Pool gather. The changed kernel stopped with RaceCondition: the gather's read brings sent to 80, while the memset was ordered only after sent 64. With prod alone moved to 49568, outside y1t, and the memset kept in place, the check passed; this isolates the placement as what set off the race.

In these runs, prod failed where a DVE write to it met the source of a gather whose sent count that write had not waited for, and held at 50816 before the change and at 49568 after the patch, both outside y1t.

Read before the verdict: src/common/arena.py:1-80, src/common/arena.py:81-160, src/schedule.py:1-80, src/order.py:1-50, src/olmo1/reduce.py:1-60, src/exaone/query.py:1-72, src/olmo1/gate_up.py:1-50.
